# Will this change to a Trainium2 kernel pass its check?

The kernel runs 3 model parts in a row (fnetl, yuan, dsdec) on the 8 cores of one Trainium2 chip. It is written with Tile and Bass and kept as a source tree under src/, which a build step joins into one file. The check builds it, runs it in the instruction-level simulator with the race detector on, and compares the outputs with a reference. The source before the change passes.

## The change

~~~diff
--- a/src/dsdec/loads.py
+++ b/src/dsdec/loads.py
@@ -13,13 +13,11 @@
     return out
 def latent(kit, place, name):
     return Load(place, kit.arena[place], kit.arena[place][:], kit.ins[name][:, :, :].rearrange("(k p) h e -> p k (h e)", k=KC))
-def early(kit):
+def plan(kit):
     a, ins, out = kit.arena, kit.ins, angles(kit)
     out += [latent(kit, "WUK", "dsdec_w_uk"), latent(kit, "WUV", "dsdec_w_uv")]
     out += layout.load(kit, "WQ3", "dsdec_w_q") + layout.load(kit, "WKV", "dsdec_w_kv")
-    return out + [Load("GCR", a["GCR"], a["GCR"][:, :], ins["dsdec_g_c"][:].unsqueeze(0).to_broadcast([3, 512]))]
-def plan(kit):
-    a, ins, out = kit.arena, kit.ins, sequence(kit, 2)
+    out.append(Load("GCR", a["GCR"], a["GCR"][:, :], ins["dsdec_g_c"][:].unsqueeze(0).to_broadcast([3, 512])))
     src = ins["dsdec_w_o"]
     out += [Load("WO3", a["WO3"], a["WO3"][:, h, :], src[128 * h : 128 * h + 128, :]) for h in range(2)]
     out += layout.paired(layout.load(kit, "WG3", "dsdec_w_gate", 4), layout.load(kit, "WU3", "dsdec_w_up", 4))
--- a/src/dsdec/stage_cache.py
+++ b/src/dsdec/stage_cache.py
@@ -21,10 +21,10 @@
         if fed and n == FED_AFTER:
             kit.stream.feed(**fed, after=(pe, pe.n))
         left.append((line, line.tick(copy(dst, out))))
-def turn(kit, b, fill=0):
+def turn(kit, b, fill=0, **fed):
     a, pe, act, dve = kit.arena, kit.pe, kit.act, kit.dve
     with kit.section(f"dsdec_turn{b}") as s:
-        turn_tiles(kit, (4, 7, 5, 6), sequence_jobs(kit, b))
+        turn_tiles(kit, (4, 7, 5, 6), sequence_jobs(kit, b), **fed)
         if fill:
             kit.fill(s, 3, fill)
         s.last()
--- a/src/fnetl/stage_norm.py
+++ b/src/fnetl/stage_norm.py
@@ -24,6 +24,7 @@
         for m in range(KD):
             ins = nc.tensor.transpose(rows[:, 128 * m : 128 * m + 128], a["Y0T"][:, m, :], a["CB"][:, :128])
         pe.hold(nc.scalar, pe.tick(ins))
+        kit.stream.feed(until="ROT0", after=(pe, pe.n))
         act.tick(nc.scalar.copy(a["Y0R"][:ROWS, :], rows))
         kit.fill(s, 4, 26)
         s.ends(act, a["Y0R"])
--- a/src/schedule.py
+++ b/src/schedule.py
@@ -21,8 +21,8 @@
 def run(tc, ins, outs):
     kit = Kit(tc, ins, outs)
     kit.stream.plan(
-        fnetl_loads.plan(kit), yuan_loads.plan(kit), dsdec_loads.sequence(kit, 1), dsdec_loads.sequence(kit, 0),
-        yuan_loads.gate_up(kit, 1), dsdec_loads.early(kit), yuan_loads.down(kit), dsdec_loads.plan(kit),
+        fnetl_loads.plan(kit), yuan_loads.plan(kit), *(dsdec_loads.sequence(kit, b) for b in (1, 0, 2)),
+        yuan_loads.gate_up(kit, 1), yuan_loads.down(kit), dsdec_loads.plan(kit),
     )
     fnetl(kit)
     yuan(kit)
@@ -32,9 +32,9 @@
     return (gather(flat(kit.arena[f"{name}{part}"]), kit.arena[f"IN{part}"][:]) for part in range(2))
 def scatter_parts(kit):
     return (scatter(kit.arena[f"OUT{part}"][:], kit.arena[f"SUM{part}"][:]) for part in range(2))
-def store(kit, out, rows):
-    for _ in kit.exchange.on_root([mybir.EngineType.SP]):
-        kit.nc.sync.dma_start(out, rows)
+def store(kit, engine, out, rows):
+    for _ in kit.exchange.on_root([engine.engine]):
+        engine.dma_start(out, rows)
 def fnetl(kit):
     a, exchange = kit.arena, kit.exchange
     stage_rows.run(kit, kit.nc.scalar.partition_id())
@@ -53,10 +53,12 @@
         stage_cache.turn(kit, 1, fill=10)
         yuan_norm.run(kit)
         exchange.start(*halves(kit, "H2T"), gather(a["LNR"][:, 80:120], a["RATE"][:]))
-        stage_cache.turn(kit, 0)
+        stage_cache.turn(kit, 0, until="ROT2")
         exchange.arrive(block=True)
     yuan_ffn.first(kit)
     yuan_ffn.run(kit)
+    send(to_root(a["Y0R"][:80, :], a["Y0G"][:], lambda r: a["Y0G"][:, r, :]))
+    store(kit, kit.nc.gpsimd, kit.outs[0][:, :].rearrange("(r p) f -> p r f", r=8), a["Y0G"][:])
     last_rows = [gather(flat(a[f"P24{part}"]), a[f"GX{part}"][:]) for part in range(2)]
     rows = [scatter(a[f"OUT{part}"][:], a[f"IN{part}"][:]) for part in range(2)]
     send(*(x for pair in zip(last_rows, rows) for x in pair))
@@ -72,14 +74,14 @@
     send(*(scatter_rows(a["CTX"][32 * b : 32 * b + 16, :], a["GC"][8 * b : 8 * b + 8]) for b in range(3)))
     stage_finish.run(kit, 1)
     stage_out.run(kit)
-    y0, y1 = a["Y0G"], a["Y1G"]
-    rows = [to_root(a["Y0R"][:80, :], y0[:], lambda r: y0[:, r, :])]
-    rows += [to_root(a[f"Y1R{h}"][:40, :], y1[:, :, h], lambda r, h=h: y1[:, r, h, :]) for h in range(2)]
-    send(gather(flat(a["OS"]), a["GO"][:]), *rows)
-    store(kit, kit.outs[0][:, :].rearrange("(r p) f -> p r f", r=8), y0[:])
-    store(kit, kit.outs[1][:, :].rearrange("(r p) (h f) -> p r h f", r=8, h=2), y1[:])
-    dsdec_ffn.run(kit)
-    send(*(to_root(flat(a[f"FS{part}"]), a[f"IN{part}"][:], lambda r, part=part: a[f"IN{part}"][:, r, 0:192]) for part in range(2)))
+    y1 = a["Y1G"]
+    rows = [to_root(a[f"Y1R{h}"][:40, :], y1[:, :, h], lambda r, h=h: y1[:, r, h, :]) for h in range(2)]
+    sums = [to_root(flat(a[f"FS{h}"]), a[f"IN{h}"][:], lambda r, h=h: a[f"IN{h}"][:, r, 0:192]) for h in range(2)]
+    with kit.exchange.over(a["GO"], *(part.dst for part in rows + sums)):
+        send(gather(flat(a["OS"]), a["GO"][:]), *rows)
+        store(kit, nc.sync, kit.outs[1][:, :].rearrange("(r p) (h f) -> p r h f", r=8, h=2), y1[:])
+        dsdec_ffn.run(kit)
+        send(*sums)
     dsdec_finish.run(kit)
     for part in range(2):
         cols = slice(1024 * part, 1024 * part + 1024)
--- a/src/yuan/attend.py
+++ b/src/yuan/attend.py
@@ -76,7 +76,6 @@
         return self.kit.pe.tick(ins)
 def run(kit, s, output):
     nc, a, pe, act, dve = kit.nc, kit.arena, kit.pe, kit.act, kit.dve
-    kit.stream.feed(until="ROT0", after=(kit.pool, kit.pool.tick(nc.gpsimd.nop())))
     p, heads = Projection(kit, s), [Head(kit, 0), Head(kit, 1)]
     for j in range(4):
         p.raw(j)
@@ -128,7 +127,6 @@
     turned = heads[1].turned_leave(full, dve, nc.vector)
     pe.hold(nc.scalar, mixed)
     act.hold(nc.tensor, act.tick(nc.scalar.copy(a["MIX"][:, 0, :], a.bank(MIXED[0], T))))
-    kit.stream.hold(nc.tensor, "WO")
     for m in range(AHEAD // 2):
         output(0, m)
     dve.hold(nc.tensor, turned)
--- a/src/yuan/stage_ffn.py
+++ b/src/yuan/stage_ffn.py
@@ -38,7 +38,9 @@
         kit.stream.feed(until="WO3", after=(kit.pool, kit.pool.tick(nc.gpsimd.nop())))
         for m in range(AHEAD, 4):
             products(kit, m, 0)
-            products(kit, m, 1)
+            ins = products(kit, m, 1)
+        pe.hold(nc.gpsimd, pe.tick(ins))
+        kit.pool.tick(nc.gpsimd.nop())
         for quarter in (2, 3):
             kit.stream.hold(nc.tensor, f"GATE1:{quarter - 2}", f"UP1:{quarter - 2}")
             for m in range(4 if quarter == 2 else 1):
~~~

## Review

The diff moves kit.stream.feed points, drops a kit.stream.hold of WO, reorders kit.stream.plan, and wraps sends in exchange.over. This look asks where stream.feed, stream.hold, stream.plan and exchange.over are defined and which other lines in src/ call them.

~~~text
$ grep -rnE 'stream\.|def (feed|hold|plan|over|start|arrive|on_root|send|release)\b|\.over\(|class (Stream|Exchange)' src
src/schedule.py:23:    kit.stream.plan(
src/schedule.py:30:    assert not kit.stream.pending, kit.stream.pending[0].key
src/schedule.py:43:    with exchange.over(*a.get("SUM0", "SUM1", "GZ", "RATEZ")):
src/schedule.py:50:    with exchange.over(*a.get("SUM0", "SUM1", "IN0", "IN1", "RATE")):
src/common/norm.py:4:def over(ap, blocks):
src/common/section.py:10:        self.kit.stream.enter(self)
src/common/lines.py:10:    def hold(self, engine, count=None):
src/common/stream.py:7:class Stream:
src/common/stream.py:18:    def plan(self, *lists):
src/common/stream.py:21:    def feed(self, size=None, *, until=None, after=None):
src/common/stream.py:37:    def start(self, load):
src/common/stream.py:47:    def hold(self, engine, *keys):
src/common/constants.py:42:    kit.stream.aside(engine, loads + extra)
src/common/constants.py:44:    nc, dve, a, hold = kit.nc, kit.dve, kit.arena, kit.stream.hold
src/common/constants.py:53:    kit.stream.hold(nc.tensor, "VECR")
src/common/fold.py:4:def start(kit, bank, residual):
src/common/exchange.py:22:class Exchange:
src/common/exchange.py:26:    def over(self, *outs, rooted=False):
src/common/exchange.py:33:    def send(self, *parts):
src/common/exchange.py:36:            with self.over(*(part.dst for part in parts), rooted=len(rooted) == len(parts)):
src/common/exchange.py:43:    def start(self, *parts):
src/common/exchange.py:49:    def arrive(self, *, block=False):
src/common/exchange.py:63:    def on_root(self, engines):
src/fnetl/stage_rows.py:14:        kit.stream.feed(until="WU1:1")
src/fnetl/stage_rows.py:25:            dve.tick(nc.vector.tensor_tensor(out[:], a["CV"][:, 4 * h : 4 * h + 4, :], norm.over(rate, 4), MULT))
src/fnetl/stage_ffn.py:14:    rate = norm.over(a["LNR"][:, 80 : 80 + ROWS], KD)
src/fnetl/stage_ffn.py:50:    kit.stream.hold(nc.tensor, "WD1:0", "WD1:1")
src/fnetl/stage_ffn.py:86:        kit.stream.feed(until="CSN", after=(pe, 3))
src/fnetl/dft.py:7:    nc, a, pe, act, dve, hold = kit.nc, kit.arena, kit.pe, kit.act, kit.dve, kit.stream.hold
src/fnetl/loads.py:4:def plan(kit):
src/dsdec/stage_cache.py:22:            kit.stream.feed(**fed, after=(pe, pe.n))
src/dsdec/stage_ffn.py:40:            over = norm.over(rate[:rows], count)
src/dsdec/loads.py:21:def plan(kit):
src/dsdec/stage_queries.py:22:        nc.vector.tensor_tensor(a["QB"][:, 0:2, :], heads[:, 0:2, :], norm.over(rate, 2), MULT)
src/dsdec/stage_queries.py:23:        raw = dve.tick(nc.vector.tensor_tensor(a["QB"][:64, 2:4, :], heads[:64, 2:4, :], norm.over(rate[:64], 2), MULT))
src/yuan/stage_ffn.py:38:        kit.stream.feed(until="WO3", after=(kit.pool, kit.pool.tick(nc.gpsimd.nop())))
src/yuan/stage_ffn.py:43:            kit.stream.hold(nc.tensor, f"GATE1:{quarter - 2}", f"UP1:{quarter - 2}")
src/yuan/stage_ffn.py:68:        kit.stream.feed(10.8, after=(pe, full))
src/yuan/stage_ffn.py:89:        kit.stream.hold(nc.tensor, "WDN")
src/yuan/enter.py:12:    dve.tick(nc.vector.tensor_tensor(cv, cv, norm.over(rows(rate, which), KZ), MULT))
(46 lines in all)
~~~

The grep answered: Stream is in src/common/stream.py, Exchange in src/common/exchange.py, and feeds stand in fnetl/stage_rows.py:14, fnetl/stage_ffn.py:86, yuan/stage_ffn.py:38 and :68, dsdec/stage_cache.py:22, among the 40 of 46 lines printed. This look asks how Stream.feed orders a load against earlier readers of its slot and on which queue it starts.

~~~text
$ cat -n src/common/stream.py | sed -n '1,75p'
1	from collections import namedtuple
2	RING = 12
3	Load = namedtuple("Load", "key target dst src")
4	Ticket = namedtuple("Ticket", "section sem value")
5	def kilobytes(load):
6	    return load.dst.free_nbytes() / 1024
7	class Stream:
8	    def __init__(self, tc):
9	        self.nc = tc.nc
10	        self.sems = [tc.alloc_semaphore(f"stream_{i}") for i in range(RING)]
11	        self.counts = [0] * RING
12	        self.turn = 0
13	        self.section = None
14	        self.pending, self.tickets = [], {}
15	        self.side, self.side_count = tc.alloc_semaphore("stream_side"), 0
16	    def enter(self, section):
17	        self.section, self.counts, self.side_count = section, [0] * RING, 0
18	    def plan(self, *lists):
19	        for loads in lists:
20	            self.pending += loads
21	    def feed(self, size=None, *, until=None, after=None):
22	        if after:
23	            after[0].hold(self.nc.sync, after[1])
24	        if until:
25	            size = sum(map(kilobytes, self.pending[: 1 + max(i for i, x in enumerate(self.pending) if x.key == until)]))
26	        while self.pending and size >= kilobytes(self.pending[0]) - 0.01:
27	            load = self.pending.pop(0)
28	            size -= kilobytes(load)
29	            self.start(load)
30	    def aside(self, engine, loads):
31	        for load in loads:
32	            engine.dma_start(load.dst, load.src).then_inc(self.side, 16)
33	        self.side_count += 16 * len(loads)
34	        for load in loads:
35	            self.section.at(self.side, self.side_count, (load.target,))
36	            self.tickets[load.key] = [Ticket(self.section, self.side, self.side_count)]
37	    def start(self, load):
38	        engine = self.nc.sync
39	        i = self.turn % RING
40	        self.turn += 1
41	        if self.counts[i]:
42	            engine.wait_ge(self.sems[i], self.counts[i])
43	        engine.dma_start(load.dst, load.src).then_inc(self.sems[i], 16)
44	        self.counts[i] += 16
45	        self.section.at(self.sems[i], self.counts[i], (load.target,))
46	        self.tickets.setdefault(load.key, []).append(Ticket(self.section, self.sems[i], self.counts[i]))
47	    def hold(self, engine, *keys):
48	        for ticket in (t for key in keys for t in self.tickets[key]):
49	            if ticket.section is self.section:
50	                engine.wait_ge(ticket.sem, ticket.value)
~~~

The earlier grep placed Exchange at src/common/exchange.py:22 with over at line 26, send at 33 and on_root at 63. This look asks what over does with the destination tiles and with a send nested inside an outer over.

~~~text
$ cat -n src/common/exchange.py | sed -n '1,80p'
1	from contextlib import contextmanager
2	from typing import NamedTuple
3	from concourse import mybir
4	from concourse.libnrt import PhysicalAddress, get_dma_mask_from_physical, logical_to_physical_core_id
5	CORES = [list(range(8))]
6	ARMS = 128
7	class Part(NamedTuple):
8	    src: object
9	    dst: object
10	    form: dict
11	    slot: object = None
12	def gather(src, dst):
13	    return Part(src, dst, dict(repeat="R p f -> S p R f"))
14	def scatter(src, dst):
15	    return Part(src, dst, dict(rearrange="R p S f -> S p R f"))
16	def scatter_tokens(src, dst):
17	    return Part(src, dst, dict(rearrange="R (S b) c -> S (b R) c"))
18	def scatter_rows(src, dst):
19	    return Part(src, dst, dict(rearrange="R (S h) c -> S R h c"))
20	def to_root(src, dst, slot):
21	    return Part(src, dst, {}, slot)
22	class Exchange:
23	    def __init__(self, tc):
24	        self.tc, self.opened, self.sems, self.under_way = tc, None, [], []
25	    @contextmanager
26	    def over(self, *outs, rooted=False):
27	        outs = [out[:] for out in outs]
28	        with self.tc.collective(replica_groups=CORES, shared_outs=outs, sems=len(outs), alternate_barrier_sems=rooted) as cc:
29	            self.opened, self.sems = cc, list(cc.sems)
30	            yield
31	            assert not self.sems and not self.under_way, f"{len(self.sems)} sends are missing"
32	            self.opened = None
33	    def send(self, *parts):
34	        rooted = [part for part in parts if part.slot]
35	        if not self.opened:
36	            with self.over(*(part.dst for part in parts), rooted=len(rooted) == len(parts)):
37	                return self.send(*parts)
38	        self.start(*(part for part in parts if not part.slot))
39	        self.arrive(block=bool(rooted))
40	        if rooted:
41	            self._to_root([(part, self.sems.pop(0)) for part in rooted])
42	        self.tc.no_sync_barrier()
43	    def start(self, *parts):
44	        for part in parts:
45	            arrived = self.sems.pop(0)
46	            step = self.opened.remote_dma_broadcast_einops(part.dst, part.src, remote_sem=arrived, **part.form)
47	            self.under_way.append((part.dst, arrived, step))
48	        self.tc.no_sync_barrier()
49	    def arrive(self, *, block=False):
50	        for dst, arrived, step in self.under_way:
51	            self.opened.wait_inc(arrived, step, acquire=[dst], block_collective=block)
52	        self.under_way = []
53	    def _to_root(self, parts):
54	        cc = self.opened
55	        for arm in self.tc.SwitchCoreId([mybir.EngineType.Pool], n=ARMS):
56	            rank, root = place_of(arm)
57	            engines = get_dma_mask_from_physical(int(arm), root.phys)
58	            for part, arrived in parts:
59	                cc.remote_dma(part.slot(rank), part.src, remote_sem=arrived, pid=root.pnc, routing_id=root.rid, dma_engine_mask=engines)
60	            if rank == 0:
61	                for part, arrived in parts:
62	                    cc.wait_inc(arrived, sum(masks_to_root(arm)), acquire=[part.dst])
63	    def on_root(self, engines):
64	        for arm in self.tc.SwitchCoreId(engines, n=ARMS):
65	            if place_of(arm)[0] == 0:
66	                yield arm
67	def place_of(arm):
68	    rank = arm.logical % 8
69	    return rank, PhysicalAddress.from_phys(logical_to_physical_core_id(arm.logical - rank, arm.node_id_4))
70	def masks_to_root(arm):
71	    cores = [logical_to_physical_core_id(arm.logical + r, arm.node_id_4) for r in range(8)]
72	    return [get_dma_mask_from_physical(core, int(arm)).bit_count() for core in cores]
~~~

Stream.feed issues loads on nc.sync in plan order, behind a hold where after= is given, and Stream.hold waits only for tickets of the current section. Exchange.over takes one semaphore per output, and send reuses an open one. This look asks which sends, stores and section calls surround each changed line in src/schedule.py.

~~~text
$ cat -n src/schedule.py | sed -n '14,93p'
14	from src.yuan import prepare, stage_attention, stage_finish
15	from src.yuan import stage_ffn as yuan_ffn
16	from src.yuan import stage_norm as yuan_norm
17	def spec():
18	    return {**fnetl_config.SPEC, **yuan_config.SPEC, **dsdec_config.SPEC}
19	def flat(t):
20	    return t[:].rearrange("p m t -> p (m t)")
21	def run(tc, ins, outs):
22	    kit = Kit(tc, ins, outs)
23	    kit.stream.plan(
24	        fnetl_loads.plan(kit), yuan_loads.plan(kit), dsdec_loads.sequence(kit, 1), dsdec_loads.sequence(kit, 0),
25	        yuan_loads.gate_up(kit, 1), dsdec_loads.early(kit), yuan_loads.down(kit), dsdec_loads.plan(kit),
26	    )
27	    fnetl(kit)
28	    yuan(kit)
29	    dsdec(kit)
30	    assert not kit.stream.pending, kit.stream.pending[0].key
31	def halves(kit, name):
32	    return (gather(flat(kit.arena[f"{name}{part}"]), kit.arena[f"IN{part}"][:]) for part in range(2))
33	def scatter_parts(kit):
34	    return (scatter(kit.arena[f"OUT{part}"][:], kit.arena[f"SUM{part}"][:]) for part in range(2))
35	def store(kit, out, rows):
36	    for _ in kit.exchange.on_root([mybir.EngineType.SP]):
37	        kit.nc.sync.dma_start(out, rows)
38	def fnetl(kit):
39	    a, exchange = kit.arena, kit.exchange
40	    stage_rows.run(kit, kit.nc.scalar.partition_id())
41	    exchange.send(*halves(kit, "X1B"))
42	    stage_ffn.run(kit)
43	    with exchange.over(*a.get("SUM0", "SUM1", "GZ", "RATEZ")):
44	        exchange.send(*scatter_parts(kit))
45	        prepare.turn_angles(kit, (4, 5))
46	        stage_norm.run(kit)
47	        exchange.send(gather(flat(a["ZR"]), a["GZ"][:]), gather(a["LNZ"][:, 40:80], a["RATEZ"][:]))
48	def yuan(kit):
49	    a, exchange, send = kit.arena, kit.exchange, kit.exchange.send
50	    with exchange.over(*a.get("SUM0", "SUM1", "IN0", "IN1", "RATE")):
51	        stage_attention.run(kit)
52	        send(*scatter_parts(kit))
53	        stage_cache.turn(kit, 1, fill=10)
54	        yuan_norm.run(kit)
55	        exchange.start(*halves(kit, "H2T"), gather(a["LNR"][:, 80:120], a["RATE"][:]))
56	        stage_cache.turn(kit, 0)
57	        exchange.arrive(block=True)
58	    yuan_ffn.first(kit)
59	    yuan_ffn.run(kit)
60	    last_rows = [gather(flat(a[f"P24{part}"]), a[f"GX{part}"][:]) for part in range(2)]
61	    rows = [scatter(a[f"OUT{part}"][:], a[f"IN{part}"][:]) for part in range(2)]
62	    send(*(x for pair in zip(last_rows, rows) for x in pair))
63	def dsdec(kit):
64	    nc, a, send = kit.nc, kit.arena, kit.exchange.send
65	    stage_cache.run(kit)
66	    stage_enter.run(kit)
67	    stage_queries.run(kit)
68	    send(scatter_tokens(a["QS"][:], a["GQ"][:]))
69	    stage_finish.run(kit, 0)
70	    kit.tc.no_sync_barrier()
71	    stage_attend.run(kit)
72	    send(*(scatter_rows(a["CTX"][32 * b : 32 * b + 16, :], a["GC"][8 * b : 8 * b + 8]) for b in range(3)))
73	    stage_finish.run(kit, 1)
74	    stage_out.run(kit)
75	    y0, y1 = a["Y0G"], a["Y1G"]
76	    rows = [to_root(a["Y0R"][:80, :], y0[:], lambda r: y0[:, r, :])]
77	    rows += [to_root(a[f"Y1R{h}"][:40, :], y1[:, :, h], lambda r, h=h: y1[:, r, h, :]) for h in range(2)]
78	    send(gather(flat(a["OS"]), a["GO"][:]), *rows)
79	    store(kit, kit.outs[0][:, :].rearrange("(r p) f -> p r f", r=8), y0[:])
80	    store(kit, kit.outs[1][:, :].rearrange("(r p) (h f) -> p r h f", r=8, h=2), y1[:])
81	    dsdec_ffn.run(kit)
82	    send(*(to_root(flat(a[f"FS{part}"]), a[f"IN{part}"][:], lambda r, part=part: a[f"IN{part}"][:, r, 0:192]) for part in range(2)))
83	    dsdec_finish.run(kit)
84	    for part in range(2):
85	        cols = slice(1024 * part, 1024 * part + 1024)
86	        nc.sync.dma_start(kit.outs[2][:, cols], a[f"Y2R{part}"][:24, :])
~~~

schedule.py:78-82 show Y0G, GO and the IN halves filled late, while the diff fills Y0G after yuan_ffn.run and opens IN0, IN1 and GO for the dsdec_ffn span. This look asks where these tiles and the tiles ROT0, GCR and WO (whose hold is dropped) are placed and who uses them.

~~~text
$ grep -rnE '"?(Y0G|Y1G|GO|IN0|IN1|GCR|ROT[012]?|WO|WO3|Y0R|WUK|WUV|WQ3|WKV|WDN)"|IN\{|ROT\{|Y1R|\b(Y0G|Y1G|GO|IN0|GCR|WUK|WQ3|WKV)\b' src
src/schedule.py:32:    return (gather(flat(kit.arena[f"{name}{part}"]), kit.arena[f"IN{part}"][:]) for part in range(2))
src/schedule.py:50:    with exchange.over(*a.get("SUM0", "SUM1", "IN0", "IN1", "RATE")):
src/schedule.py:61:    rows = [scatter(a[f"OUT{part}"][:], a[f"IN{part}"][:]) for part in range(2)]
src/schedule.py:75:    y0, y1 = a["Y0G"], a["Y1G"]
src/schedule.py:76:    rows = [to_root(a["Y0R"][:80, :], y0[:], lambda r: y0[:, r, :])]
src/schedule.py:77:    rows += [to_root(a[f"Y1R{h}"][:40, :], y1[:, :, h], lambda r, h=h: y1[:, r, h, :]) for h in range(2)]
src/schedule.py:78:    send(gather(flat(a["OS"]), a["GO"][:]), *rows)
src/schedule.py:82:    send(*(to_root(flat(a[f"FS{part}"]), a[f"IN{part}"][:], lambda r, part=part: a[f"IN{part}"][:, r, 0:192]) for part in range(2)))
src/common/plan.py:36:    "GCR": ("K", 4960, (3, 512), bf),
src/common/plan.py:51:    "Y0R": ("W11", 2048, (128, 1024), bf),
src/common/plan.py:63:    "Y0G": ("D", 0, (80, 8, 1024), bf),
src/common/plan.py:68:    "IN0": ("IN", 0, (128, 8, 320), bf),
src/common/plan.py:69:    "IN1": ("IN", 5120, (128, 8, 320), bf),
src/common/plan.py:77:    "WO": ("B", 24576, (128, 2, 2048), bf),
src/common/plan.py:78:    "WDN": ("C", 0, (128, 6, 2048), bf),
src/common/plan.py:101:    "Y1G": ("B", 0, (40, 8, 2, 1024), bf),
src/common/plan.py:102:    "Y1R0": ("W11", 0, (128, 1024), bf),
src/common/plan.py:103:    "Y1R1": ("OUT", 8192, (128, 1024), bf),
src/common/plan.py:115:    "WQ3": ("D", 0, (128, 16, 384), bf),
src/common/plan.py:116:    "WKV": ("D", 12288, (128, 16, 72), bf),
src/common/plan.py:120:    "ROT0": ("F", 24576, (128, 8, 64), bf),
src/common/plan.py:121:    "ROT1": ("F", 25600, (128, 8, 64), bf),
src/common/plan.py:122:    "ROT2": ("F", 26624, (128, 8, 64), bf),
src/common/plan.py:123:    "WUK": ("H", 0, (128, 4, 256), bf),
src/common/plan.py:124:    "WUV": ("H", 2048, (128, 4, 256), bf),
src/common/plan.py:126:    "WO3": ("H", 4096, (128, 2, 2048), bf),
src/common/plan.py:130:    "GO": ("OUT", 0, (128, 8, 384), bf),
src/fnetl/stage_ffn.py:31:        got = a[f"IN{part}"][:].rearrange("p r (k t) -> p r k t", k=4)
src/fnetl/stage_ffn.py:89:        s.ends(pe, *a.get("IN0", "IN1", "WU1"))
src/fnetl/stage_norm.py:27:        act.tick(nc.scalar.copy(a["Y0R"][:ROWS, :], rows))
src/fnetl/stage_norm.py:29:        s.ends(act, a["Y0R"])
src/dsdec/stage_out.py:17:                w = a["WUV"][:, k, 128 * head : 128 * head + 128]
src/dsdec/stage_out.py:24:                ins = nc.tensor.matmul(out[:, m, :], a["WO3"][:, head, cols(m)], a["MX3"][:, head, :], start=head == 0, stop=head == 1)
src/dsdec/stage_out.py:29:        s.ends(pe, *a.get("CB", "GC", "GCT", "WUV", "WO3", "MX3"))
src/dsdec/stage_cache.py:31:        s.ends(pe, *a.get(f"LAT{b}", f"ROT{b}", "CB"))
src/dsdec/stage_cache.py:44:        jobs = [(a["WUKT"][:, h, :], [a["WUK"][:, k, 128 * h : 128 * h + 128] for k in range(KC)], 128) for h in range(2)]
src/dsdec/stage_cache.py:47:        s.ends(pe, *a.get("WUK", "LAT2", "ROT2", "CB"))
src/dsdec/stage_cache.py:56:    return jobs + [(a[f"ROTT{b}"][:64, :], [a[f"ROT{b}"][:, t, :] for t in range(TILES)], 64)]
src/dsdec/stage_ffn.py:14:            ins = nc.tensor.matmul(total, ident, a["GO"][:, r, :], start=False, stop=r == 7)
src/dsdec/stage_ffn.py:52:                w = a["WDN"][: FT[k][1], k, cols(KD // 2 * part + m)]
(71 lines in all)
~~~

Placement came from src/common/plan.py: line 63 puts Y0G at D+0 with 16384 bytes per partition (8*1024*2), and lines 115 and 116 put WQ3 at D+0 and WKV at D+12288, so both overlap Y0G. This look asks what else lies in D, H, B, C, IN and OUT.

~~~text
$ cat -n src/common/plan.py | sed -n '60,139p'
60	    "X1B1": ("W2", 4480, (128, 4, 80), bf),
61	    "VB": ("W7", 0, (128, 8, 80), bf),
62	    "Y0T": ("W8", 0, (128, 8, 80), bf),
63	    "Y0G": ("D", 0, (80, 8, 1024), bf),
64	    "SUM0": ("H", 2048, (128, 8, 320), bf),
65	    "SUM1": ("H", 7168, (128, 8, 320), bf),
66	    "OUT0": ("OUT", 0, (128, 8, 320), bf),
67	    "OUT1": ("OUT", 5120, (128, 8, 320), bf),
68	    "IN0": ("IN", 0, (128, 8, 320), bf),
69	    "IN1": ("IN", 5120, (128, 8, 320), bf),
70	    "GATE0": ("A", 0, (128, 8, 688), bf),
71	    "UP0": ("A", 11008, (128, 8, 688), bf),
72	    "GATE1": ("A", 22016, (128, 8, 688), bf),
73	    "UP1": ("A", 33024, (128, 8, 688), bf),
74	    "WQ": ("B", 0, (128, 16, 256), bf),
75	    "WK": ("B", 8192, (128, 16, 256), bf),
76	    "WV": ("B", 16384, (128, 16, 256), bf),
77	    "WO": ("B", 24576, (128, 2, 2048), bf),
78	    "WDN": ("C", 0, (128, 6, 2048), bf),
79	    "ZR": ("W12", 0, (128, 8, 40), bf),
80	    "LNZ": ("K", 4960, (128, 80), f32),
81	    "RATEZ": ("W9", 0, (128, 8, 40), f32),
82	    "CRS": ("W1", 0, (128, 2, 320), f32),
83	    "GZ": ("C", 2560, (128, 8, 320), bf),
84	    "GZC": ("C", 7680, (128, 8, 320), bf),
85	    "PTT": ("D", 0, (128, 2, 3, 320), bf),
86	    "V": ("D", 3840, (128, 3, 256), bf),
87	    "P": ("D", 5376, (128, 2, 3, 320), bf),
88	    "QK": ("D", 9216, (128, 4, 320), bf),
89	    "AB": ("D", 11776, (128, 2, 2, 320), bf),
90	    "MIX": ("D", 14336, (128, 2, 320), bf),
91	    "X2": ("W1", 0, (128, 16, 40), f32),
92	    "GT": ("W2", 0, (128, 2, 2, 320), bf),
93	    "RATE": ("W7", 0, (128, 8, 40), f32),
94	    "SQ2": ("W2", 2560, (128, 16, 40), bf),
95	    "H2T0": ("W2", 3840, (128, 8, 40), bf),
96	    "H2T1": ("W2", 4480, (128, 8, 40), bf),
97	    "HID": ("W6", 0, (128, 6, 320), bf),
98	    "SG": ("W9", 0, (128, 2, 320), bf),
99	    "Y1T0": ("W8", 0, (128, 8, 40), bf),
100	    "Y1T1": ("W8", 640, (128, 8, 40), bf),
101	    "Y1G": ("B", 0, (40, 8, 2, 1024), bf),
102	    "Y1R0": ("W11", 0, (128, 1024), bf),
103	    "Y1R1": ("OUT", 8192, (128, 1024), bf),
104	    "XM": ("W11", 0, (128, 16, 24), bf),
105	    "P240": ("W7", 0, (128, 8, 24), bf),
106	    "P241": ("W7", 384, (128, 8, 24), bf),
107	    "WG3": ("A", 0, (128, 16, 684), bf),
108	    "WU3": ("A", 21888, (128, 16, 684), bf),
109	    "LATT0": ("B", 0, (128, 4, 1024), bf),
110	    "LATT1": ("B", 8192, (128, 4, 1024), bf),
111	    "LATT2": ("B", 16384, (128, 4, 1024), bf),
112	    "ROTT0": ("B", 24576, (128, 1024), bf),
113	    "ROTT1": ("B", 26624, (128, 1024), bf),
114	    "ROTT2": ("B", 28672, (128, 1024), bf),
115	    "WQ3": ("D", 0, (128, 16, 384), bf),
116	    "WKV": ("D", 12288, (128, 16, 72), bf),
117	    "LAT0": ("F", 0, (128, 8, 512), bf),
118	    "LAT1": ("F", 8192, (128, 8, 512), bf),
119	    "LAT2": ("F", 16384, (128, 8, 512), bf),
120	    "ROT0": ("F", 24576, (128, 8, 64), bf),
121	    "ROT1": ("F", 25600, (128, 8, 64), bf),
122	    "ROT2": ("F", 26624, (128, 8, 64), bf),
123	    "WUK": ("H", 0, (128, 4, 256), bf),
124	    "WUV": ("H", 2048, (128, 4, 256), bf),
125	    "WUKT": ("B", 30720, (128, 2, 512), bf),
126	    "WO3": ("H", 4096, (128, 2, 2048), bf),
127	    "GX0": ("W2", 0, (128, 8, 192), bf),
128	    "GX1": ("W2", 3072, (128, 8, 192), bf),
129	    "X3T": ("W12", 0, (128, 16, 24), bf),
130	    "GO": ("OUT", 0, (128, 8, 384), bf),
131	    "X4": ("W1", 0, (128, 16, 24), f32),
132	    "DR": ("W2", 0, (128, 576), f32),
133	    "SQ3": ("W2", 2560, (128, 16, 24), bf),
134	    "H3T": ("W2", 3840, (128, 16, 24), bf),
135	    "PR": ("W6", 0, (128, 1040), bf),
136	    "PRT": ("W6", 2080, (128, 9, 96), bf),
137	    "CTX": ("W6", 3808, (128, 512), bf),
138	    "OS": ("W7", 0, (128, 16, 24), bf),
139	    "Y2T": ("W8", 0, (128, 16, 24), bf),
~~~

plan.py showed Y0G at D+0 to 16384 overlapping WQ3, D+0 to 12288, and WKV, D+12288 to 14592. Whether WQ3 is loaded before the moved Y0G send depends on the feeds and the plan order. This look asks which loads yuan/stage_ffn.py starts at lines 38 and 68, and what orders them.

~~~text
$ cat -n src/yuan/stage_ffn.py | sed -n '16,95p'
16	    got = a[f"IN{half}"][:].rearrange("p r (k t) -> p r k t", k=KD // 2)
17	    for k in range(at, at + per):
18	        for out, name in zip(outputs(kit, m), ("GATE", "UP")):
19	            ins = kit.nc.tensor.matmul(
20	                out, a[f"{name}{half}"][:, k, first : first + count], got[:, :, k, :],
21	                start=quarter == 0 and k == 0, stop=quarter == 3 and k == at + per - 1,
22	            )
23	    return ins
24	def first(kit):
25	    pe = kit.pe
26	    with kit.section("yuan_ffn_first") as s:
27	        for m in range(AHEAD):
28	            products(kit, m, 0)
29	            ins = products(kit, m, 1)
30	        pe.tick(ins)
31	        s.last()
32	        s.ends(pe, *kit.arena.get("IN0", "GATE0", "UP0"))
33	        s.ends_all(pe)
34	def run(kit):
35	    nc, a, pe, act, dve = kit.nc, kit.arena, kit.pe, kit.act, kit.dve
36	    with kit.section("yuan_ffn") as s:
37	        made = []
38	        kit.stream.feed(until="WO3", after=(kit.pool, kit.pool.tick(nc.gpsimd.nop())))
39	        for m in range(AHEAD, 4):
40	            products(kit, m, 0)
41	            products(kit, m, 1)
42	        for quarter in (2, 3):
43	            kit.stream.hold(nc.tensor, f"GATE1:{quarter - 2}", f"UP1:{quarter - 2}")
44	            for m in range(4 if quarter == 2 else 1):
45	                ins = products(kit, m, quarter)
46	        for m, (_, count) in enumerate(FT):
47	            if m >= 4:
48	                dve.hold(nc.tensor, made[m - 4])
49	                for quarter in range(3):
50	                    products(kit, m, quarter)
51	            if m:
52	                ins = products(kit, m, 3)
53	            full = pe.tick(ins)
54	            (gate, up), scaled, gated = outputs(kit, m), a["GT"][:count, m % 2], a["SG"][:count, m % 2, :]
55	            pe.hold(nc.vector, full)
56	            rate = a["RATE"][:count].rearrange("p r t -> p (r t)")
57	            over = dve.tick(nc.vector.tensor_tensor(scaled[:, 0, :], gate, rate, MULT))
58	            dve.tick(nc.vector.tensor_tensor(scaled[:, 1, :], up, rate, MULT))
59	            dve.hold(nc.scalar, over)
60	            act.hold(nc.vector, act.tick(nc.scalar.activation(gated, scaled[:, 0, :], SILU)))
61	            dve.chain()
62	            if m == len(FT) - 1:
63	                nc.vector.tensor_tensor(a["HID"][64 : 64 + count, m, :], gated, scaled[:, 1, :], MULT)
64	            made.append(dve.tick(nc.vector.tensor_tensor(a["HID"][:count, m, :], gated, scaled[:, 1, :], MULT)))
65	        s.ends(act, a["GT"])
66	        s.ends(dve, *a.get("GT", "RATE"))
67	        s.ends(pe, *a.get("IN0", "IN1", "GATE0", "UP0", "GATE1", "UP1"))
68	        kit.stream.feed(10.8, after=(pe, full))
69	        nc.scalar.preload_act_table_set(norm.TABLES)
70	        def product(blocks, outs):
71	            for m, out in zip(blocks, outs):
72	                for k in range(len(FT) - 1):
73	                    if m == 0:
74	                        dve.hold(nc.tensor, made[k])
75	                    nc.tensor.matmul(out, a["WDN"][:, k, cols(m)], a["HID"][:, k, :], start=k == 0, stop=False)
76	            if blocks[0] == 0:
77	                dve.hold(nc.tensor, made[-1])
78	            return [
79	                nc.tensor.matmul(out, a["WDN"][half, len(FT) - 1, cols(m)], a["HID"][half, len(FT) - 1, :], start=False, stop=True)
80	                for half, m, out in zip((slice(0, SHORT), slice(64, 64 + SHORT)), blocks, outs)
81	            ]
82	        def last_rows(part):
83	            act.hold(nc.vector)
84	            dve.chain()
85	            late = a[f"OUT{part}"][:, 7, :].rearrange("p (m t) -> p m t", m=8)[:, :, LATE:]
86	            dve.tick(nc.vector.tensor_tensor(a[f"P24{part}"][:], late, a["XM"][:, 8 * part : 8 * part + 8, :], mybir.AluOpType.add))
87	            s.ends(dve, a[f"P24{part}"])
88	        dve.hold(nc.tensor, made[2])
89	        kit.stream.hold(nc.tensor, "WDN")
90	        evacuate.by_receiver(kit, s, KD, (4, 5, 6, 7, 0, 1, 2, 3), product, per_part=8, tokens=ROWS, after_part=last_rows)
91	        s.last()
92	        s.ends(pe, *a.get("HID", "WDN"))
93	        s.ends(act, a["SG"])
94	        s.ends(dve, *a.get("SG", "HID", "XM"))
95	        s.ends_all(pe, act, dve)
~~~

stage_ffn.py:38 starts loads up to WO3 before the moved Y0G send, and the new plan list puts WQ3 and WKV ahead of WO3, so both are due in D before Y0G. This look asks how kit.arena resolves two tiles of one region and what it does with the displaced one.

~~~text
$ grep -rnE 'class (Arena|Kit|Section|Region)|def (__getitem__|get|at|ends|ends_all|last|section|bank|fill|chain)\b|release|\.tile\(|PLAN|REGIONS|tile_pool|overlap|WQ3|WKV|_load|def load' src
src/schedule.py:5:from src.dsdec import loads as dsdec_loads
src/schedule.py:10:from src.fnetl import loads as fnetl_loads
src/schedule.py:13:from src.yuan import loads as yuan_loads
src/schedule.py:24:        fnetl_loads.plan(kit), yuan_loads.plan(kit), dsdec_loads.sequence(kit, 1), dsdec_loads.sequence(kit, 0),
src/schedule.py:25:        yuan_loads.gate_up(kit, 1), dsdec_loads.early(kit), yuan_loads.down(kit), dsdec_loads.plan(kit),
src/common/section.py:1:class Section:
src/common/section.py:13:    def ends(self, line, *tensors):
src/common/section.py:15:    def ends_all(self, *lines):
src/common/section.py:18:    def at(self, sem, value, tensors):
src/common/section.py:20:    def last(self):
src/common/kit.py:6:class Kit:
src/common/kit.py:18:    def section(self, name):
src/common/kit.py:20:    def fill(self, s, bank, count):
src/common/arena.py:2:from src.common.plan import PLACES, REGIONS
src/common/arena.py:5:class Arena:
src/common/arena.py:8:        total = sum(REGIONS.values())
src/common/arena.py:12:        for name, size in REGIONS.items():
src/common/arena.py:18:    def __getitem__(self, name):
src/common/arena.py:25:            assert offset + size <= REGIONS[region], (name, offset + size, REGIONS[region])
src/common/arena.py:28:    def get(self, *names):
src/common/arena.py:30:    def bank(self, i, cols, *, rows=128, at=0, dtype=mybir.dt.float32):
src/common/lines.py:12:    def chain(self):
src/common/constants.py:35:def table_loads(kit):
src/common/plan.py:3:REGIONS = {
src/common/plan.py:115:    "WQ3": ("D", 0, (128, 16, 384), bf),
src/common/plan.py:116:    "WKV": ("D", 12288, (128, 16, 72), bf),
src/common/layout.py:4:def load(kit, place, name, pieces=1, first=0):
src/build.py:158:def load(name):
src/fnetl/loads.py:6:    identity, tables = constants.table_loads(kit)
src/dsdec/loads.py:19:    out += layout.load(kit, "WQ3", "dsdec_w_q") + layout.load(kit, "WKV", "dsdec_w_kv")
src/dsdec/stage_queries.py:15:                w = a["WQ3"][:, k, first : first + count]
src/dsdec/stage_queries.py:26:            ins = nc.tensor.matmul(down, h[:, k, :], a["WKV"][:, k, :], start=k == 0, stop=k == KD - 1)
src/dsdec/stage_queries.py:47:        s.ends(pe, *a.get("SQ3", "ONES_B", "H3T", "WQ3", "WKV", "WUKT", "QB", "M3"))
~~~

The grep showed WQ3 and WKV read by matmuls in src/dsdec/stage_queries.py:15 and :26, after the moved send in the order of schedule.py, and pointed to src/common/arena.py:18 for placement. This look asks whether arena names are fixed addresses or slots with tracked release.

~~~text
$ cat -n src/common/arena.py | sed -n '1,34p'
1	from concourse import mybir
2	from src.common.plan import PLACES, REGIONS
3	BANK = 512
4	SIZE = {mybir.dt.bfloat16: 2, mybir.dt.float32: 4}
5	class Arena:
6	    def __init__(self, nc):
7	        self.nc, self.placed = nc, {}
8	        total = sum(REGIONS.values())
9	        nc.alloc_sbuf_tensor("arena", [128, total], mybir.dt.uint8, align_bytes=64)
10	        base = nc.sbuf_base - total
11	        self.start = {}
12	        for name, size in REGIONS.items():
13	            self.start[name] = base
14	            base += size
15	        self.touched = set()
16	        self.used = set()
17	        self.banks = [nc.alloc_psum_tensor(f"bank{i}", [128, BANK], mybir.dt.float32) for i in range(8)]
18	    def __getitem__(self, name):
19	        self.used.add(name)
20	        if name not in self.placed:
21	            region, offset, shape, dtype = PLACES[name]
22	            size = SIZE[dtype]
23	            for n in shape[1:]:
24	                size *= n
25	            assert offset + size <= REGIONS[region], (name, offset + size, REGIONS[region])
26	            self.placed[name] = self.nc.alloc_sbuf_tensor_at(name, list(shape), dtype, offset=self.start[region] + offset)
27	        return self.placed[name]
28	    def get(self, *names):
29	        return [self[name] for name in names]
30	    def bank(self, i, cols, *, rows=128, at=0, dtype=mybir.dt.float32):
31	        self.touched.add(i)
32	        whole = self.banks[i][:]
33	        return (whole if dtype == mybir.dt.float32 else whole.bitcast(dtype))[:rows, at : at + cols]
~~~

arena.py:26 gives each name a fixed address through alloc_sbuf_tensor_at and tracks no displacement, so Y0G lands on the loaded WQ3. This look asks what the library does with a read whose bytes another overlapping tensor has written since.

~~~text
$ grep -rnE 'alloc_sbuf_tensor_at|another tensor|other tensor|overlapping tensor|overlaps|clobber|overwritten|stale|uninitiali[sz]ed read|unwritten' lib/concourse
(library or docs, not printed)
~~~

The matches at lib/concourse/bass_utils.py:1395 and lib/concourse/bass_interp.py:1122 do not show how a read of displaced bytes is treated. This look asks whether the docs state what the simulator reports when overlapping SBUF tensors are read after another one was written there.

~~~text
$ grep -rnE 'sbuf_tensor_at|overlap.*(tensor|SBUF|address)|same (memory|bytes|address)|belongs? to|owner|last written by|uninitiali|written by another|race detector' docs
(library or docs, not printed)
~~~

The docs matches pointed to docs/trainium-docs/programming-models/02-tile.md:154, which deals with the order of aliases outside section bodies and at their edges; they did not name the report for a displaced read. This look asks whether the library names an error for reading bytes another tensor now holds.

~~~text
$ grep -rnE '(another|different|other) (tensor|tile|allocation)('"'"'s)?\b.*(read|writ|bytes)|(read|writ|bytes).*(another|different|other) (tensor|tile|allocation)|class \w*(Read|Race|Uninit|Stale|Conflict)\w*|[Uu]ninit\w*(Read|_read| read| SBUF| memory)|read_tracking|last_writer' lib/concourse
(library or docs, not printed)
~~~

The library answered the question: lib/concourse/bass_interp_rust.pyi:462 says that unwritten bytes, or bytes of another tensor, raise by default. With the loads and the moved Y0G send sharing D, the question is whether the check stops at the WQ3 read. Open: fnetl use of F, A and B before the ROT0 feed, and what dsdec_ffn writes during the new over block.

## Verdict

1. The change moves the Y0G send and store from after stage_out.run (schedule.py:74-79) to directly after yuan_ffn.run, before dsdec(kit).
2. plan.py:63 places Y0G at D+0 with 8*1024*2 = 16384 bytes per partition on 80 partitions. plan.py:115-116 place WQ3 at D+0 (16*384*2 = 12288 bytes) and WKV at D+12288 (16*72*2 = 2304 bytes). arena.py:26 gives fixed addresses, so both lie under Y0G on its 80 partitions.
3. yuan/stage_ffn.py:38 feeds through WO3 at the start of yuan_ffn. stream.py:25-29 pops in plan order, and the new dsdec plan lists WQ3 and WKV before WO3. Both are therefore issued before the new Y0G send.
4. Their reads come after it: stage_queries.py:15 and :26, ended at :47. Before the change these reads preceded Y0G, and that order was the guard. No reload follows.
5. For sections with done=, 02-tile.md:154 says that Tile, in code between section bodies and where a body begins or ends, orders accesses to two tensors that alloc_sbuf_tensor_at put on shared bytes under different names as it orders overlapping accesses to one tensor (a handle built by hand is excepted), so the load and the Y0G write are likely ordered rather than racing. On the root, WQ3 then reads Y0G bytes, and bass_interp_rust.pyi:461-463 says that by default a read of bytes whose last write went through another tensor raises.
6. Exchange semaphores: five outputs, three popped by the first send and two by the second (exchange.py:28-41), so the count closes. IN0, IN1 and OUT overlap within dsdec_ffn remains open.
7. The earlier ROT0 feed, against fnetl users of F, A and B, and the dropped WO hold remain open; they weigh less.

Forecast: bad read.

## The check

~~~text
tile_stack_fnetl_yuan_dsdec.py: 41 modules, 1917 lines
E   concourse.bass_interp.WorkerFailure: Worker process crashed during simulation: 1 (exit code 1)
E   Worker 1 raised RuntimeError: Attempt to read data for sbuf tensor timed_kernel/WQ3_121 (id: 34) accessed memory that's potentially conflicting with
E     - timed_kernel/Y0G_2273 (debug: Some(OpDebugInfo(OpDebugInfoData { op_name: None, tensorizer_id: None, filename: Some("tile_stack_fnetl_yuan_dsdec.py"), lineno: Some(260), bass_funcname: Some("common_arena__Arena.__getitem__"), kernel_name: Some("test_tile_stack_fnetl_yuan_dsdec:timed_kernel"), 
E    [len(self.mem_ids) = 139]
E   caused by RuntimeError: in instruction I-2586: OpDebugInfo(OpDebugInfoData { op_name: None, tensorizer_id: None, filename: Some("tile_stack_fnetl_yuan_dsdec.py"), lineno: Some(876), bass_funcname: Some("dsdec_stage_queries__run"), kernel_name: Some("test_tile_stack_fnetl_yuan_dsdec:timed_kernel"), 
1 failed
~~~

## Finding the cause

The run answered: the read of WQ3 in dsdec_stage_queries met bytes of Y0G, as the D overlap at plan.py:63 and :115 says. LAT0 and LAT1 at F+0 to 16384 match the Y0G size. This look asks which region sizes exist and what else plan.py places in F, and in the other regions, before line 60.

~~~text
$ cat -n src/common/plan.py | sed -n '1,60p'
1	from concourse import mybir
2	bf, f32 = mybir.dt.bfloat16, mybir.dt.float32
3	REGIONS = {
4	    "K": 7552,
5	    "A": 44032,
6	    "B": 32768,
7	    "C": 24576,
8	    "D": 16384,
9	    "F": 27648,
10	    "H": 12288,
11	    "OUT": 10240,
12	    "IN": 10240,
13	    "W1": 2560,
14	    "W2": 6144,
15	    "W6": 4864,
16	    "W7": 1280,
17	    "W8": 1280,
18	    "W9": 1664,
19	    "W11": 4096,
20	    "W12": 768,
21	    "W13": 2304,
22	}
23	PLACES = {
24	    "CB": ("K", 0, (128, 640), bf),
25	    "ONES_B": ("K", 1280, (128, 128), bf),
26	    "IDF": ("K", 1536, (128, 128), f32),
27	    "VECB": ("K", 2048, (128, 108), bf),
28	    "YGA": ("K", 2272, (128, 16), f32),
29	    "EPS": ("K", 2336, (128, 1), f32),
30	    "TURN3": ("K", 2368, (128, 2), bf),
31	    "COS2": ("K", 2400, (128, 320), bf),
32	    "SIN2": ("K", 3040, (128, 320), bf),
33	    "M3": ("K", 3680, (128, 128), bf),
34	    "STAT": ("K", 4064, (128, 64), f32),
35	    "LNR": ("K", 4320, (128, 160), f32),
36	    "GCR": ("K", 4960, (3, 512), bf),
37	    "QP": ("K", 5984, (128, 5, 3, 32), bf),
38	    "MASK": ("K", 7488, (128, 1), f32),
39	    "ZERO": ("K", 6976, (128, 256), bf),
40	    "X": ("A", 0, (128, 5, 1024), bf),
41	    "CD": ("A", 10240, (128, 8, 1024), bf),
42	    "SD": ("A", 26624, (128, 8, 1024), bf),
43	    "CT": ("C", 0, (128, 2, 640), bf),
44	    "X1R": ("C", 0, (128, 8, 80), f32),
45	    "CTT": ("C", 2560, (128, 5, 160), bf),
46	    "PT": ("C", 4160, (128, 8, 2, 80), bf),
47	    "XO": ("C", 6720, (128, 1024), bf),
48	    "TABF": ("C", 8768, (128, 512), f32),
49	    "VECR": ("C", 10816, (128, 128), bf),
50	    "CSN": ("C", 11584, (80, 2, 4, 64), bf),
51	    "Y0R": ("W11", 2048, (128, 1024), bf),
52	    "H1": ("C", 15360, (128, 4, 640), bf),
53	    "WU1": ("D", 0, (128, 8, 512), bf),
54	    "WD1": ("D", 8192, (128, 4, 1024), bf),
55	    "FOLD": ("H", 0, (128, 4, 256), bf),
56	    "VS": ("W1", 0, (128, 8, 80), f32),
57	    "CV": ("W2", 0, (128, 8, 80), f32),
58	    "SQ": ("W2", 2560, (128, 8, 80), bf),
59	    "X1B0": ("W2", 3840, (128, 4, 80), bf),
60	    "X1B1": ("W2", 4480, (128, 4, 80), bf),
~~~

plan.py lines 1-60 hold no F tile, and REGIONS gives F 27648 bytes, enough for 16384 from F+0. This look asks which places in the whole of src/ name region F, and which lines use LAT0, LAT1, or the names built from LAT and ROT.

~~~text
$ grep -rnE '\("F",|LAT[0-9]?\b|"LAT|"ROT|LAT\{|ROT\{|Y0G' src
src/schedule.py:56:        stage_cache.turn(kit, 0, until="ROT2")
src/schedule.py:60:    send(to_root(a["Y0R"][:80, :], a["Y0G"][:], lambda r: a["Y0G"][:, r, :]))
src/schedule.py:61:    store(kit, kit.nc.gpsimd, kit.outs[0][:, :].rearrange("(r p) f -> p r f", r=8), a["Y0G"][:])
src/common/plan.py:63:    "Y0G": ("D", 0, (80, 8, 1024), bf),
src/common/plan.py:109:    "LATT0": ("B", 0, (128, 4, 1024), bf),
src/common/plan.py:110:    "LATT1": ("B", 8192, (128, 4, 1024), bf),
src/common/plan.py:111:    "LATT2": ("B", 16384, (128, 4, 1024), bf),
src/common/plan.py:112:    "ROTT0": ("B", 24576, (128, 1024), bf),
src/common/plan.py:113:    "ROTT1": ("B", 26624, (128, 1024), bf),
src/common/plan.py:114:    "ROTT2": ("B", 28672, (128, 1024), bf),
src/common/plan.py:117:    "LAT0": ("F", 0, (128, 8, 512), bf),
src/common/plan.py:118:    "LAT1": ("F", 8192, (128, 8, 512), bf),
src/common/plan.py:119:    "LAT2": ("F", 16384, (128, 8, 512), bf),
src/common/plan.py:120:    "ROT0": ("F", 24576, (128, 8, 64), bf),
src/common/plan.py:121:    "ROT1": ("F", 25600, (128, 8, 64), bf),
src/common/plan.py:122:    "ROT2": ("F", 26624, (128, 8, 64), bf),
src/fnetl/stage_norm.py:27:        kit.stream.feed(until="ROT0", after=(pe, pe.n))
src/dsdec/stage_cache.py:31:        s.ends(pe, *a.get(f"LAT{b}", f"ROT{b}", "CB"))
src/dsdec/stage_cache.py:32:        s.ends(act, *a.get(f"LATT{b}", f"ROTT{b}"))
src/dsdec/stage_cache.py:33:        s.ends(dve, *a.get(f"LATT{b}", f"ROTT{b}"))
src/dsdec/stage_cache.py:47:        s.ends(pe, *a.get("WUK", "LAT2", "ROT2", "CB"))
src/dsdec/stage_cache.py:48:        s.ends(act, *a.get("WUKT", "LATT2", "ROTT2"))
src/dsdec/stage_cache.py:49:        s.ends(dve, *a.get("WUKT", "LATT2", "ROTT2", "QP", "M3", "TURN3"))
src/dsdec/stage_cache.py:54:        tiles = [a[f"LAT{b}"][:, t, cols(k)] for t in range(TILES)]
src/dsdec/stage_cache.py:55:        jobs.append((a[f"LATT{b}"][:, k, :], tiles, 128))
src/dsdec/stage_cache.py:56:    return jobs + [(a[f"ROTT{b}"][:64, :], [a[f"ROT{b}"][:, t, :] for t in range(TILES)], 64)]
src/dsdec/stage_attend.py:29:            q, keys = (a["QP"][:, k, b, :], a[f"LATT{b}"][:, k, cols]) if k < KC else (a["QP"][:64, k, b, :], a[f"ROTT{b}"][:64, cols])
src/dsdec/stage_attend.py:88:                p, lat = prt[:, t, 32 * b : 32 * b + 32], a[f"LAT{b}"][:, t, :]
src/dsdec/stage_attend.py:112:        s.ends(pe, *a.get(*(f"{name}{b}" for name in ("LATT", "ROTT") for b in range(MINE))))
src/dsdec/stage_attend.py:113:        s.ends(pe, *a.get("QP", "GQ", "CB", "LNB", "M3", "KT", "LNT", "PR", "PD", "PRT", "LAT0", "LAT1", "LAT2"))
src/dsdec/loads.py:7:    out = [Load(f"LAT{b}", a[f"LAT{b}"], a[f"LAT{b}"][:, t : t + 4], whole[:, t : t + 4]) for t in (0, 4)]
src/dsdec/loads.py:8:    return out + [Load(f"ROT{b}", a[f"ROT{b}"], a[f"ROT{b}"][:], ins["dsdec_rot_past"][b].rearrange("(p t) c -> p t c", t=TILES))]
~~~

The displaced tile should have no later reader unless it is loaded again first. The earlier grep showed the LAT tiles ended in src/dsdec/stage_cache.py:31 and :47. This look asks which LAT and ROT tiles each turn reads, which lines end them, and what run still reads after the moved send.

~~~text
$ cat -n src/dsdec/stage_cache.py | sed -n '1,57p'
1	from concourse import mybir
2	from src.common.constants import IDENT, TURN_D
3	from src.common.layout import cols
4	from src.dsdec.config import KC, TILES
5	ALU, BF = mybir.AluOpType, mybir.dt.bfloat16
6	FED_AFTER = 4
7	def turn_tiles(kit, banks, jobs, **fed):
8	    nc, a, pe = kit.nc, kit.arena, kit.pe
9	    left = []
10	    for n, (dst, tiles, rows) in enumerate(jobs):
11	        if n >= len(banks):
12	            line, count = left[n - len(banks)]
13	            line.hold(nc.tensor, count)
14	        width = 128 * len(tiles)
15	        out = a.bank(banks[n % len(banks)], width, rows=rows, dtype=BF)
16	        for j, tile in enumerate(tiles):
17	            ins = nc.tensor.transpose(out[:, 128 * j : 128 * j + 128], tile, a["CB"][:, :128])
18	        line, engine = (kit.dve, nc.vector) if n % 2 else (kit.act, nc.scalar)
19	        copy = nc.vector.tensor_copy if n % 2 else nc.scalar.copy
20	        pe.hold(engine, pe.tick(ins))
21	        if fed and n == FED_AFTER:
22	            kit.stream.feed(**fed, after=(pe, pe.n))
23	        left.append((line, line.tick(copy(dst, out))))
24	def turn(kit, b, fill=0, **fed):
25	    a, pe, act, dve = kit.arena, kit.pe, kit.act, kit.dve
26	    with kit.section(f"dsdec_turn{b}") as s:
27	        turn_tiles(kit, (4, 7, 5, 6), sequence_jobs(kit, b), **fed)
28	        if fill:
29	            kit.fill(s, 3, fill)
30	        s.last()
31	        s.ends(pe, *a.get(f"LAT{b}", f"ROT{b}", "CB"))
32	        s.ends(act, *a.get(f"LATT{b}", f"ROTT{b}"))
33	        s.ends(dve, *a.get(f"LATT{b}", f"ROTT{b}"))
34	        s.ends_all(pe, act, dve)
35	def run(kit):
36	    nc, a, pe, act, dve = kit.nc, kit.arena, kit.pe, kit.act, kit.dve
37	    with kit.section("dsdec_prepare") as s:
38	        nc.vector.memset(a["QP"][:], 0.0)
39	        turn = nc.vector.tensor_scalar_mul(a["M3"][:64, 64:128], a["CB"][:64, TURN_D : TURN_D + 64], a["TURN3"][:64, 1:2])
40	        dve.tick(turn)
41	        dve.chain()
42	        m3, cos = a["M3"][:64, 0:64], a["TURN3"][:64, 0:1]
43	        dve.tick(nc.vector.scalar_tensor_tensor(m3, a["CB"][:64, IDENT : IDENT + 64], cos, a["M3"][:64, 64:128], ALU.mult, ALU.add))
44	        jobs = [(a["WUKT"][:, h, :], [a["WUK"][:, k, 128 * h : 128 * h + 128] for k in range(KC)], 128) for h in range(2)]
45	        turn_tiles(kit, range(7), jobs + sequence_jobs(kit, 2), size=16.2)
46	        s.last()
47	        s.ends(pe, *a.get("WUK", "LAT2", "ROT2", "CB"))
48	        s.ends(act, *a.get("WUKT", "LATT2", "ROTT2"))
49	        s.ends(dve, *a.get("WUKT", "LATT2", "ROTT2", "QP", "M3", "TURN3"))
50	        s.ends_all(pe, act, dve)
51	def sequence_jobs(kit, b):
52	    a, jobs = kit.arena, []
53	    for k in range(KC):
54	        tiles = [a[f"LAT{b}"][:, t, cols(k)] for t in range(TILES)]
55	        jobs.append((a[f"LATT{b}"][:, k, :], tiles, 128))
56	    return jobs + [(a[f"ROTT{b}"][:64, :], [a[f"ROT{b}"][:, t, :] for t in range(TILES)], 64)]
~~~

F is excluded: src/dsdec/stage_attend.py:88 still reads the LAT tiles after the moved send, and :113 ends LAT0, LAT1 and LAT2. stage_cache.py:45 feeds up to 16.2 kilobytes more in dsdec_prepare. This look asks what the dsdec plan lists after WO3 in sizes and order, in particular a reload of WDN at C+0.

~~~text
$ cat -n src/dsdec/loads.py | sed -n '1,36p'
1	from src.common import layout
2	from src.common.stream import Load
3	from src.dsdec.config import HID, KC, TILES
4	def sequence(kit, b):
5	    a, ins = kit.arena, kit.ins
6	    whole = ins["dsdec_lat_past"][b].rearrange("(p t) c -> p t c", t=TILES)
7	    out = [Load(f"LAT{b}", a[f"LAT{b}"], a[f"LAT{b}"][:, t : t + 4], whole[:, t : t + 4]) for t in (0, 4)]
8	    return out + [Load(f"ROT{b}", a[f"ROT{b}"], a[f"ROT{b}"][:], ins["dsdec_rot_past"][b].rearrange("(p t) c -> p t c", t=TILES))]
9	def angles(kit):
10	    t, out = kit.arena["TURN3"], []
11	    for c, name in enumerate(("dsdec_cos", "dsdec_sin")):
12	        out += [Load("TURN3", t, t[32 * h : 32 * h + 32, c : c + 1], kit.ins[name][:, :].rearrange("o e -> e o")) for h in range(2)]
13	    return out
14	def latent(kit, place, name):
15	    return Load(place, kit.arena[place], kit.arena[place][:], kit.ins[name][:, :, :].rearrange("(k p) h e -> p k (h e)", k=KC))
16	def plan(kit):
17	    a, ins, out = kit.arena, kit.ins, angles(kit)
18	    out += [latent(kit, "WUK", "dsdec_w_uk"), latent(kit, "WUV", "dsdec_w_uv")]
19	    out += layout.load(kit, "WQ3", "dsdec_w_q") + layout.load(kit, "WKV", "dsdec_w_kv")
20	    out.append(Load("GCR", a["GCR"], a["GCR"][:, :], ins["dsdec_g_c"][:].unsqueeze(0).to_broadcast([3, 512])))
21	    src = ins["dsdec_w_o"]
22	    out += [Load("WO3", a["WO3"], a["WO3"][:, h, :], src[128 * h : 128 * h + 128, :]) for h in range(2)]
23	    out += layout.paired(layout.load(kit, "WG3", "dsdec_w_gate", 4), layout.load(kit, "WU3", "dsdec_w_up", 4))
24	    wd, src = a["WDN"], ins["dsdec_w_down"]
25	    out += [Load("WD3", wd, wd[:, k, :], src[128 * k : 128 * k + 128, :]) for k in range(5)]
26	    return out + [Load("WD3", wd, wd[: HID - 640, 5, :], src[640:HID, :])]
~~~

C is a candidate because plan.py:78 puts WDN there, ended by yuan/stage_ffn.py:92. This look asks which call sites pass size or until to a feed, so that the first dsdec load into C can be dated, and which names of src/ lie in region C.

~~~text
$ grep -rnE 'size=|until=|feed\(|turn_tiles\(|\("C",|"WDN"|layout\.|def (load|paired)|over\(rate|bf\),.*# ' src
src/schedule.py:56:        stage_cache.turn(kit, 0, until="ROT2")
src/common/stream.py:21:    def feed(self, size=None, *, until=None, after=None):
src/common/plan.py:43:    "CT": ("C", 0, (128, 2, 640), bf),
src/common/plan.py:44:    "X1R": ("C", 0, (128, 8, 80), f32),
src/common/plan.py:45:    "CTT": ("C", 2560, (128, 5, 160), bf),
src/common/plan.py:46:    "PT": ("C", 4160, (128, 8, 2, 80), bf),
src/common/plan.py:47:    "XO": ("C", 6720, (128, 1024), bf),
src/common/plan.py:48:    "TABF": ("C", 8768, (128, 512), f32),
src/common/plan.py:49:    "VECR": ("C", 10816, (128, 128), bf),
src/common/plan.py:50:    "CSN": ("C", 11584, (80, 2, 4, 64), bf),
src/common/plan.py:52:    "H1": ("C", 15360, (128, 4, 640), bf),
src/common/plan.py:78:    "WDN": ("C", 0, (128, 6, 2048), bf),
src/common/plan.py:83:    "GZ": ("C", 2560, (128, 8, 320), bf),
src/common/plan.py:84:    "GZC": ("C", 7680, (128, 8, 320), bf),
src/common/layout.py:4:def load(kit, place, name, pieces=1, first=0):
src/common/layout.py:13:def paired(first, second):
src/build.py:158:def load(name):
src/fnetl/stage_rows.py:14:        kit.stream.feed(until="WU1:1")
src/fnetl/stage_rows.py:25:            dve.tick(nc.vector.tensor_tensor(out[:], a["CV"][:, 4 * h : 4 * h + 4, :], norm.over(rate, 4), MULT))
src/fnetl/stage_ffn.py:86:        kit.stream.feed(until="CSN", after=(pe, 3))
src/fnetl/loads.py:16:    out += [tables] + layout.load(kit, "WU1", "fnetl_w_m0up", 2)
src/fnetl/loads.py:17:    return out + layout.load(kit, "WD1", "fnetl_w_m0down", 2)
src/fnetl/stage_norm.py:27:        kit.stream.feed(until="ROT0", after=(pe, pe.n))
src/dsdec/stage_cache.py:7:def turn_tiles(kit, banks, jobs, **fed):
src/dsdec/stage_cache.py:22:            kit.stream.feed(**fed, after=(pe, pe.n))
src/dsdec/stage_cache.py:27:        turn_tiles(kit, (4, 7, 5, 6), sequence_jobs(kit, b), **fed)
src/dsdec/stage_cache.py:45:        turn_tiles(kit, range(7), jobs + sequence_jobs(kit, 2), size=16.2)
src/dsdec/stage_ffn.py:40:            over = norm.over(rate[:rows], count)
src/dsdec/stage_ffn.py:52:                w = a["WDN"][: FT[k][1], k, cols(KD // 2 * part + m)]
src/dsdec/stage_ffn.py:62:        s.ends(pe, *a.get("X3T", "GO", "CB", "SQ3", "ONES_B", "WG3", "WU3", "HID3", "WDN"))
src/dsdec/loads.py:19:    out += layout.load(kit, "WQ3", "dsdec_w_q") + layout.load(kit, "WKV", "dsdec_w_kv")
src/dsdec/loads.py:23:    out += layout.paired(layout.load(kit, "WG3", "dsdec_w_gate", 4), layout.load(kit, "WU3", "dsdec_w_up", 4))
src/dsdec/loads.py:24:    wd, src = a["WDN"], ins["dsdec_w_down"]
src/dsdec/stage_queries.py:22:        nc.vector.tensor_tensor(a["QB"][:, 0:2, :], heads[:, 0:2, :], norm.over(rate, 2), MULT)
src/dsdec/stage_queries.py:23:        raw = dve.tick(nc.vector.tensor_tensor(a["QB"][:64, 2:4, :], heads[:64, 2:4, :], norm.over(rate[:64], 2), MULT))
src/yuan/stage_ffn.py:38:        kit.stream.feed(until="WO3", after=(kit.pool, kit.pool.tick(nc.gpsimd.nop())))
src/yuan/stage_ffn.py:70:        kit.stream.feed(10.8, after=(pe, full))
src/yuan/stage_ffn.py:77:                    nc.tensor.matmul(out, a["WDN"][:, k, cols(m)], a["HID"][:, k, :], start=k == 0, stop=False)
src/yuan/stage_ffn.py:81:                nc.tensor.matmul(out, a["WDN"][half, len(FT) - 1, cols(m)], a["HID"][half, len(FT) - 1, :], start=False, stop=True)
src/yuan/stage_ffn.py:91:        kit.stream.hold(nc.tensor, "WDN")
(50 lines in all)
~~~

loads.py lists the dsdec reload of WDN last, after four pairs of WG3 and WU3, and stage_ffn.py:52 reads it late; the earlier list of 50 lines was cut. This look asks which lines in src/dsdec feed the stream or load anything into the arena otherwise.

~~~text
$ grep -rnE 'stream|feed|dma_start|SwitchCore|WDN|WD3' src/dsdec
src/dsdec/stage_cache.py:22:            kit.stream.feed(**fed, after=(pe, pe.n))
src/dsdec/stage_ffn.py:52:                w = a["WDN"][: FT[k][1], k, cols(KD // 2 * part + m)]
src/dsdec/stage_ffn.py:62:        s.ends(pe, *a.get("X3T", "GO", "CB", "SQ3", "ONES_B", "WG3", "WU3", "HID3", "WDN"))
src/dsdec/loads.py:2:from src.common.stream import Load
src/dsdec/loads.py:24:    wd, src = a["WDN"], ins["dsdec_w_down"]
src/dsdec/loads.py:25:    out += [Load("WD3", wd, wd[:, k, :], src[128 * k : 128 * k + 128, :]) for k in range(5)]
src/dsdec/loads.py:26:    return out + [Load("WD3", wd, wd[: HID - 640, 5, :], src[640:HID, :])]
~~~

In src/dsdec the one feed is stage_cache.py:22, so 10.8 plus 16.2 kilobytes leave loads pending, and the assertion at schedule.py:30 needs them fed elsewhere. This look asks for every feed call in src/, to date the first WD3 load into C+0.

~~~text
$ grep -rnE '\.feed\(' src
src/fnetl/stage_rows.py:14:        kit.stream.feed(until="WU1:1")
src/fnetl/stage_ffn.py:86:        kit.stream.feed(until="CSN", after=(pe, 3))
src/fnetl/stage_norm.py:27:        kit.stream.feed(until="ROT0", after=(pe, pe.n))
src/dsdec/stage_cache.py:22:            kit.stream.feed(**fed, after=(pe, pe.n))
src/yuan/stage_ffn.py:38:        kit.stream.feed(until="WO3", after=(kit.pool, kit.pool.tick(nc.gpsimd.nop())))
src/yuan/stage_ffn.py:70:        kit.stream.feed(10.8, after=(pe, full))
src/yuan/stage_finish.py:11:            kit.stream.feed(until="WD3", after=(kit.pool, sent))
src/yuan/prepare.py:26:        kit.stream.feed(13.6, after=(pe, pe.n))
~~~

The list shows eight feed calls; src/yuan/stage_finish.py:11 is the one that reaches WD3, and schedule.py runs stage_finish after stage_queries. This look asks on which half that feed runs and what orders the loads into C behind a reader of Y0G there.

~~~text
$ cat -n src/yuan/stage_finish.py | sed -n '1,40p'
1	from concourse import mybir
2	from src.common import fold
3	from src.yuan.config import KZ, ROWS
4	ADD = mybir.AluOpType.add
5	def run(kit, part):
6	    nc, a, pe, act, dve = kit.nc, kit.arena, kit.pe, kit.act, kit.dve
7	    with kit.section(f"yuan_finish{part}") as s:
8	        y, rows_out = a[f"Y1T{part}"], a[f"Y1R{part}"]
9	        if part == 0:
10	            sent = kit.pool.tick(nc.gpsimd.nop())
11	            kit.stream.feed(until="WD3", after=(kit.pool, sent))
12	        pe.hold(nc.vector, fold.receive(kit, s, part, part, first=True, place="IN"))
13	        bank = a.bank(part, 320).rearrange("p (m t) -> p m t", m=KZ)
14	        n = dve.tick(nc.vector.tensor_tensor(y[:], bank, a["X2"][:, KZ * part : KZ * part + KZ, :], ADD))
15	        dve.hold(nc.tensor, n)
16	        rows = a.bank(2 + part, 1024, rows=ROWS, dtype=mybir.dt.bfloat16)
17	        for j in range(KZ):
18	            ins = nc.tensor.transpose(rows[:, 128 * j : 128 * j + 128], y[:, j, :], a["CB"][:, :128])
19	        pe.hold(nc.scalar, pe.tick(ins))
20	        act.tick(nc.scalar.copy(rows_out[:ROWS, :], rows))
21	        s.ends(act, rows_out)
22	        s.last()
23	        s.ends(pe, y, a["CB"])
24	        s.ends(dve, y, a["X2"])
25	        s.ends_all(pe, act, dve)
~~~

The tail of plan.py after line 139 was not read yet, and a tile placed there may lie in C or in IN. This look asks whether lines 139 on place any further tile in C+0 to 16384, or one in IN that dsdec_ffn uses inside the new over block.

~~~text
$ cat -n src/common/plan.py | sed -n '136,175p'
136	    "PRT": ("W6", 2080, (128, 9, 96), bf),
137	    "CTX": ("W6", 3808, (128, 512), bf),
138	    "OS": ("W7", 0, (128, 16, 24), bf),
139	    "Y2T": ("W8", 0, (128, 16, 24), bf),
140	    "SG3": ("W9", 0, (128, 6, 24), bf),
141	    "GT3": ("W2", 0, (128, 2, 6, 24), f32),
142	    "FS0": ("W9", 576, (128, 8, 24), bf),
143	    "FS1": ("W9", 960, (128, 8, 24), bf),
144	    "HID3": ("W9", 1344, (128, 6, 24), bf),
145	    "Y2R0": ("W11", 0, (128, 1024), bf),
146	    "Y2R1": ("W11", 2048, (128, 1024), bf),
147	    "QS": ("OUT", 0, (24, 1224), bf),
148	    "GQ": ("OUT", 2464, (24, 1224), bf),
149	    "KT": ("W13", 0, (128, 3), bf),
150	    "GC": ("OUT", 6144, (24, 2, 512), bf),
151	    "GCT": ("W13", 1152, (128, 2, 4, 24), bf),
152	    "QB": ("W13", 1920, (128, 4, 24), bf),
153	    "MX3": ("W13", 2112, (128, 2, 24), bf),
154	    "LNT": ("W13", 2208, (128, 5, 3), bf),
155	    "PD": ("W13", 2240, (128, 3), bf),
156	    "LNB": ("W13", 64, (3, 512), bf),
157	}
~~~

Still open is whether a load issued inside a section waits for an alias's earlier reader, here the store from Y0G. This look asks how a section opens its body, which engines it covers and how it hands over its tensors at its edges.

~~~text
$ cat -n src/common/section.py | sed -n '1,40p'
1	class Section:
2	    def __init__(self, kit, name):
3	        self.kit, self.done = kit, {}
4	        self.guard = kit.tc.tile_critical(name=name, done=self.done)
5	    def __enter__(self):
6	        for line in self.kit.lines:
7	            line.n = 0
8	        self.kit.arena.touched.clear()
9	        self.kit.arena.used.clear()
10	        self.kit.stream.enter(self)
11	        self.guard.__enter__()
12	        return self
13	    def ends(self, line, *tensors):
14	        self.at(line.sem, line.n, tensors)
15	    def ends_all(self, *lines):
16	        for line in lines:
17	            self.ends(line, *(self.kit.arena.banks[i] for i in sorted(self.kit.arena.touched)))
18	    def at(self, sem, value, tensors):
19	        self.done.setdefault((sem, value), []).extend(t[:] for t in tensors)
20	    def last(self):
21	        for line in self.kit.lines:
22	            if line.n:
23	                line.chain()
24	                line.tick(line.engine.nop())
25	                self.at(line.sem, line.n, ())
26	    def __exit__(self, *exc):
27	        listed = {t.name for tensors in self.done.values() for t in tensors}
28	        missing = {name for name in self.kit.arena.used if self.kit.arena.placed[name].name not in listed}
29	        assert exc[0] or not missing, f"done= leaves out {sorted(missing)}: the section would drain"
30	        for line in self.kit.lines:
31	            assert exc[0] or not line.n or (line.sem, line.n) in self.done, "last() is missing"
32	        return self.guard.__exit__(*exc)
~~~

The last looks answered: stage_finish.py:9-11 sends the loads up to WD3 in yuan_finish0, after the WQ3 and WKV readers, and plan.py:136-157 adds no tile in C. section.py:18-19, called from stream.py:45, enters each load target in the section's done=. This run asks whether C+0 serves Y0G from its send until the WD3 loads.

The message names a read of WQ3 in dsdec_stage_queries meeting bytes last written as Y0G. plan.py:63 places Y0G at D+0 with 16384 bytes on 80 partitions, over WQ3 at D+0 (plan.py:115) and WKV at D+12288 (plan.py:116). yuan/stage_ffn.py:38 loads both, being ahead of WO3 in the plan. The change then sends Y0G to the root at schedule.py:60, before stage_queries.py:15 and :26 read the two weights. Formerly that send followed stage_out.run, after those reads. So the moved send, with the place in D left as it was, set the failure off. C+0 is free then: yuan's WDN ends at yuan/stage_ffn.py, and the dsdec loads into WDN start at stage_finish.py:11.

~~~diff
--- a/src/common/plan.py
+++ b/src/common/plan.py
@@ -60,7 +60,7 @@
     "X1B1": ("W2", 4480, (128, 4, 80), bf),
     "VB": ("W7", 0, (128, 8, 80), bf),
     "Y0T": ("W8", 0, (128, 8, 80), bf),
-    "Y0G": ("D", 0, (80, 8, 1024), bf),
+    "Y0G": ("C", 0, (80, 8, 1024), bf),
     "SUM0": ("H", 2048, (128, 8, 320), bf),
     "SUM1": ("H", 7168, (128, 8, 320), bf),
     "OUT0": ("OUT", 0, (128, 8, 320), bf),
~~~

The check likely passes: Y0G then lies in C between the last read of yuan's WDN and the WD3 loads, which the alias order at the section's edge likely holds behind the store. The remaining doubt is the open exchange block around dsdec_ffn and the earlier ROT0 feed.

~~~text
tile_stack_fnetl_yuan_dsdec.py: 41 modules, 1917 lines
Relative error of output 0 in the simulator: 2.731e-03
Relative error of output 1 in the simulator: 6.042e-03
Relative error of output 2 in the simulator: 7.212e-03
1 passed
~~~

## Why

plan.py:63 placed Y0G at D+0 with 16384 bytes per partition, over WQ3 (plan.py:115) and WKV (plan.py:116). The feed at yuan/stage_ffn.py:38 starts both loads, since the plan lists them before WO3. The change sends Y0G right after yuan_ffn.run, ahead of the reads of both weights in dsdec/stage_queries.py. The changed kernel's run stopped on worker 1 in dsdec_stage_queries, at a read of WQ3 potentially conflicting with Y0G. With only Y0G's place moved to C+0, the check passed.

Where the check passed, Y0G was sent after the last reads of the weights loaded earlier beneath it; where it failed, Y0G was sent between the load of WQ3 and its reads.

Read before the verdict: src/common/stream.py:1-75, src/common/exchange.py:1-80, src/schedule.py:14-93, src/common/plan.py:60-139, src/yuan/stage_ffn.py:16-95, src/common/arena.py:1-34.
